# Will this change to a Trainium2 kernel pass its check?

The kernel runs 3 model parts in a row (nemotron, olmoe, olmo) on the 8 cores of one Trainium2 chip. It is written with Tile and Bass and kept as a source tree under src/, which a build step joins into one file. The check builds it, runs it in the instruction-level simulator with the race detector on, and compares the outputs with a reference. The source before the change passes.

## The change

~~~diff
--- a/src/common/norm.py
+++ b/src/common/norm.py
@@ -1,6 +1,7 @@
 from src.common.kinds import ACT
 BN_CHUNK = 512
 def inverse_root(P, out, mean_square, scale, eps):
-    P.nc.scalar.activation(out, mean_square, ACT.Ln, bias=P.consts.eps(eps)[0 : out.shape[0], :], scale=scale)
+    first = P.nc.scalar.activation(out, mean_square, ACT.Ln, bias=P.consts.eps(eps)[0 : out.shape[0], :], scale=scale)
     P.nc.scalar.activation(out, out, ACT.Exp, scale=-0.5)
+    return first
 
--- a/src/common/stream.py
+++ b/src/common/stream.py
@@ -4,7 +4,7 @@
 SLOT_BYTES = 8192
 N_SLOTS = 20
 RING_BYTES = SLOT_BYTES * N_SLOTS
-DEPTH = 8
+DEPTH = 4
 GATED = True
 DMA_INC = 16
 @dataclass
--- a/src/nemotron/plan.py
+++ b/src/nemotron/plan.py
@@ -3,7 +3,7 @@
 from src.common.stream import Load, runs
 from src.nemotron import config as c
 STAGES = ["n_intake", "n_attn", "n_oproj", "n_up", "n_down", "n_close"]
-QKV_CHUNK, O_CHUNK, UP_RUN = 6, 8, 384
+QKV_CHUNK, O_CHUNK, UP_CHUNK, UP_RUN = 6, 8, 3, 384
 def bufs():
     own, t = c.OWN_T, c.T
     return [
@@ -72,10 +72,10 @@
     o = ins["nemotron_w_o"].rearrange("(j p) c -> p j c", p=128)
     for i in range(c.KT // O_CHUNK):
         out.append(Load(f"n_o{i}", (O_CHUNK, c.OWN), [(lambda t: t[:], o[:, i * O_CHUNK : (i + 1) * O_CHUNK, :])]))
-    up = ins["nemotron_w_up"].rearrange("(j p) c -> p j c", p=128)
-    for i in range(N_CORES):
-        rows = up[:, i * c.OWN_T : (i + 1) * c.OWN_T, :]
-        out.append(runs(f"n_up{i}", rows, UP_RUN))
+    up = ins["nemotron_w_up"].rearrange("(r i p) c -> i p r c", p=128, i=c.OWN_T)
+    for i in range(c.OWN_T):
+        for k, r in enumerate(range(0, N_CORES, UP_CHUNK)):
+            out.append(runs(f"n_up{i}_{k}", up[i][:, r : min(r + UP_CHUNK, N_CORES), :], UP_RUN))
     down = ins["nemotron_w_down"].rearrange("(f p) c -> p f c", p=128)
     for i in range(N_CORES):
         out.append(Load(f"n_dn{i}", (c.FF_T, c.OWN), [(lambda t: t[:], down[:, :, i * c.OWN : (i + 1) * c.OWN])]))
--- a/src/nemotron/up.py
+++ b/src/nemotron/up.py
@@ -3,7 +3,7 @@
 from src.common.matmul import Group
 from src.common.stream import columns
 from src.nemotron import config as c
-from src.nemotron.plan import UP_RUN
+from src.nemotron.plan import UP_CHUNK, UP_RUN
 BANK = 3
 def groups(P):
     banks = [P.bank(BANK + n, (2, c.EXTRA), F32, f"n_up{n}") for n in range(-(-c.FF_T // 2))]
@@ -13,7 +13,7 @@
     xg = P.tile("n_xg")
     for r in range(N_CORES):
         last = i == c.OWN_T - 1 and r == N_CORES - 1
-        w = columns(P.stream.take(f"n_up{r}"), i, f, UP_RUN)
+        w = columns(P.stream.take(f"n_up{i}_{r // UP_CHUNK}"), r % UP_CHUNK, f, UP_RUN)
         ins = group.add(w, xg[:, i, r, :], last)
         P.kept.setdefault("n_up_first", ins)
 def start(P):
@@ -21,6 +21,7 @@
     for i in range(c.OWN_T - 1):
         for f in range(c.FF_T):
             contract(P, every[f], i, f)
+        release(P, i)
     return P.kept["n_up_first"]
 def finish(P):
     nc, every = P.nc, P.kept["n_up"]
@@ -33,8 +34,10 @@
         if f:
             square(P, f - 1)
     square(P, c.FF_T - 1)
-    for r in range(N_CORES):
-        P.stream.release(f"n_up{r}")
+    release(P, c.OWN_T - 1)
+def release(P, i):
+    for k in range(-(-N_CORES // UP_CHUNK)):
+        P.stream.release(f"n_up{i}_{k}")
 def square(P, f):
     t = P.tile("n_u")[:, f % 3, :]
     P.nc.scalar.activation(t, t, ACT.Relu, bias=P.tile("n_cc")[:, f, 1:2])
--- a/src/olmo/qkv.py
+++ b/src/olmo/qkv.py
@@ -13,22 +13,24 @@
     x = x[:].rearrange("p r i t -> p (r i) t")
     qk, v = P.bank(0, (2, c.OWN), F32, "o_qkps", lanes=c.B), P.bank(1, (c.OWN,), F32, "o_vps", lanes=c.B)
     gq, gv = Group(P, qk[:]), Group(P, v[:])
+    for g, part in ((gq, slice(0, 2)), (gv, slice(2, 3))):
+        for k in range(c.KT):
+            w = P.stream.take(f"o_qkv{k // QKV_CHUNK}")[:, k % QKV_CHUNK]
+            ins = g.add(x[:, k, :], w[:, part, :], k == c.KT - 1)
+            first = first or ins
+        if g is gq:
+            sums(P, qk)
     for i in range(c.KT // QKV_CHUNK):
-        w = P.stream.take(f"o_qkv{i}")
-        for jj in range(QKV_CHUNK):
-            k = i * QKV_CHUNK + jj
-            ins = gq.add(x[:, k, :], w[:, jj, 0:2, :], k == c.KT - 1)
-            first = first or ins
-            gv.add(x[:, k, :], w[:, jj, 2, :], k == c.KT - 1)
         P.stream.release(f"o_qkv{i}")
-    ssq = P.tile("o_ssq")
-    for i in range(2):
-        nc.scalar.activation(P.tile("o_junk")[:], qk[:, i, :], ACT.Square, accum_out=ssq[:, i : i + 1])
-    token_sums.rows_of_columns(P, P.tile("o_ssqr")[:], ssq[:], 3, "o_ssqps")
-    token_sums.send(P, P.tile("o_ssqs")[:], P.tile("o_ssqr")[:])
     nc.vector.tensor_tensor(P.tile("o_qg")[:].rearrange("p (s h) e -> p s (h e)", s=2), qk[:], P.tile("o_gbc")[:], ALU.mult)
     copy(P, P.tile("o_v")[:].rearrange("p h e -> p (h e)"), v[:], "act")
     return first
+def sums(P, qk):
+    ssq = P.tile("o_ssq")
+    for i in range(2):
+        P.nc.scalar.activation(P.tile("o_junk")[:], qk[:, i, :], ACT.Square, accum_out=ssq[:, i : i + 1])
+    token_sums.rows_of_columns(P, P.tile("o_ssqr")[:], ssq[:], 3, "o_ssqps")
+    token_sums.send(P, P.tile("o_ssqs")[:], P.tile("o_ssqr")[:])
 def finish(P):
     nc, tot, t1, cs = P.nc, P.tile("o_tot"), P.tile("o_t1"), P.tile("o_cs")
     turn(P, t1[:], P.tile("o_t2")[:], P.tile("o_qg")[:], cs[:, 0, :], cs[:, 1, :])
--- a/src/olmoe/attention.py
+++ b/src/olmoe/attention.py
@@ -12,7 +12,7 @@
     cs = P.tile("e_cs")
     turn(P, t1[:], P.tile("e_t2")[:], P.tile("e_qg")[:], cs[:, 0, :], cs[:, 1, :])
     total = token_sums.total_columns(P, P.tile("e_ssqs")[:], 2, 4, "e_totps")
-    inverse_root(P, tot[:], total, 1.0 / c.D, c.EPS)
+    first = inverse_root(P, tot[:], total, 1.0 / c.D, c.EPS)
     qkn, qkt = P.tile("e_qkn"), P.tile("e_qkt")
     ps = P.bank(2, (2 * c.HEADS, c.T), BF16, "e_qktps")
     for i in range(2):
@@ -21,6 +21,7 @@
         for h in range(i * c.HEADS, (i + 1) * c.HEADS):
             transpose(P, ps[:, h, :], qkn[:, h, :])
     copy(P, qkt[:], ps[:], "act")
+    return first
 def weights(P, h):
     nc, k, qkt = P.nc, P.consts, P.tile("e_qkt")
     ps = P.bank(3 + h, (c.T,), F32, f"e_sps{h}")
@@ -41,11 +42,12 @@
     Group(P, m[:]).add(v[:, h, :], pt[:, h, :], last=True)
     copy(P, out[:, h, :], m[:], ("act", "dve")[h])
 def run(P):
-    queries(P)
+    first = queries(P)
     mixed = P.tile("e_mix")
     for h in range(c.HEADS):
         weights(P, h)
     for h in range(c.HEADS):
         mix(P, h)
         P.exchange.gather(mixed[:, h], P.tile("e_mixs")[:, h, :], "R p t -> S p R t")
+    return first
 
--- a/src/olmoe/qkv.py
+++ b/src/olmoe/qkv.py
@@ -10,21 +10,24 @@
     nc, xg = P.nc, P.tile("e_xg")
     qk, v = P.bank(0, (2, c.OWN), F32, "e_qkps"), P.bank(1, (c.OWN,), F32, "e_vps")
     gq, gv = Group(P, qk[:]), Group(P, v[:])
-    for n, k in enumerate(c.ARRIVAL):
-        w, last = P.stream.take(f"e_qkv{k // QKV_CHUNK}")[:, k % QKV_CHUNK], n == c.KT - 1
-        ins = gq.add(xg[:, k, :], w[:, 0:2, :], last)
-        gv.add(xg[:, k, :], w[:, 2, :], last)
-        first = first or ins
+    for g, part in ((gq, slice(0, 2)), (gv, slice(2, 3))):
+        for n, k in enumerate(c.ARRIVAL):
+            w = P.stream.take(f"e_qkv{k // QKV_CHUNK}")[:, k % QKV_CHUNK]
+            ins = g.add(xg[:, k, :], w[:, part, :], n == c.KT - 1)
+            first = first or ins
+        if g is gq:
+            sums(P, qk)
     for i in range(c.KT // QKV_CHUNK):
         P.stream.release(f"e_qkv{i}")
+    qg = P.tile("e_qg")[:].rearrange("p (s h) e -> p s (h e)", s=2)
+    nc.vector.scalar_tensor_tensor(qg, qk[:], P.tile("e_rstd")[:, 0:1], P.tile("e_gbc")[:], ALU.mult, ALU.mult)
+    scaled(P, P.tile("e_v")[:].rearrange("p h e -> p (h e)"), v[:], P.tile("e_rstd")[:, 0:1], "act")
+    return first
+def sums(P, qk):
     intake.norm(P)
     rstd, ssq = P.tile("e_rstd")[:, 0:1], P.tile("e_ssq")
     for i in range(2):
-        nc.scalar.activation(P.tile("e_junk")[:], qk[:, i, :], ACT.Square, scale=rstd, accum_out=ssq[:, i : i + 1])
+        P.nc.scalar.activation(P.tile("e_junk")[:], qk[:, i, :], ACT.Square, scale=rstd, accum_out=ssq[:, i : i + 1])
     token_sums.rows_of_columns(P, P.tile("e_ssqr")[:], ssq[:], 4, "e_ssqps")
     token_sums.send(P, P.tile("e_ssqs")[:], P.tile("e_ssqr")[:])
-    qg = P.tile("e_qg")[:].rearrange("p (s h) e -> p s (h e)", s=2)
-    nc.vector.scalar_tensor_tensor(qg, qk[:], rstd, P.tile("e_gbc")[:], ALU.mult, ALU.mult)
-    scaled(P, P.tile("e_v")[:].rearrange("p h e -> p (h e)"), v[:], rstd, "act")
-    return first
 
--- a/src/schedule.py
+++ b/src/schedule.py
@@ -40,7 +40,7 @@
         bufs = [*consts.bufs(STAGES[0], STAGES[-1]), *n_plan.bufs(), *e_plan.bufs(), *o_plan.bufs()]
         P.arena = Arena(sbuf_pool, psum_pool, bufs, STAGES, RING_BYTES)
         P.exchange = Exchange(tc)
-        P.hbm = {f"y{i}": nc.dram_tensor(f"y{i}_all", list(outs[i].shape), BF16) for i in range(2)}
+        P.hbm = {f"y{i}": nc.dram_tensor(f"y{i}_all", list(outs[i].shape), BF16, addr_space="Shared") for i in range(2)}
         P.stream = Stream(tc, P.arena)
         P.stream.add(n_plan.loads(ins))
         P.stream.add(e_plan.loads(ins))
@@ -53,7 +53,7 @@
 def nemotron(P):
     enter, load, tile = P.arena.enter, P.stream.run, P.tile
     n_intake.load(P)
-    load("n_dn1")
+    load("n_dn0")
     P.consts = consts.Consts(P.nc, P.arena)
     n_tables.load(P)
     e_tables.load(P)
@@ -64,18 +64,19 @@
     P.exchange.open([tile("n_mix"), tile("n_xg"), tile("n_sts")], 3 + 3 + 1)
     n_attention.run(P)
     enter("n_oproj")
-    load("n_dn4", after=n_oproj.run(P))
+    load("n_dn3", after=n_oproj.run(P))
     n_stats.send(P)
     e_tables.run(P)
     o_tables.run(P)
     enter("n_up")
     load("e_qkv2", after=n_up.start(P))
+    load("e_u0_1")
     n_stats.spread(P)
     n_up.finish(P)
     enter("n_down")
     P.exchange.open([tile("n_yr"), tile("e_x")], 3 + 3)
     n_down.run(P)
-    load("e_u1_0")
+    load("e_u1_1")
     enter("n_close")
     n_close.run(P)
 def olmoe(P):
@@ -85,17 +86,16 @@
     n_close.natural(P)
     enter("e_qkv")
     P.exchange.open([*map(tile, ("e_ssqs", "e_mix", "e_xm", "e_mss")), P.hbm["y0"]], 1 + 2 + 2 + 1 + 1)
-    e_qkv.run(P)
-    load("e_u2_1")
+    load("e_u2_1", after=e_qkv.run(P))
     e_intake.own(P)
     enter("e_attn")
-    e_attention.run(P)
+    load("e_d1_1", after=e_attention.run(P))
     enter("e_oproj")
-    e_oproj.run(P)
-    load("e_u3_1")
+    load("e_u3_0", after=e_oproj.run(P))
     e_oproj.sums(P)
     enter("e_experts")
     first = e_experts.gate_up(P, 0)
+    load("e_u3_1", after=P.kept["e_first"])
     e_oproj.norm(P)
     n_close.send(P)
     e_experts.start(P, first)
~~~

## Review

The change reorders weight loads, cuts DEPTH from 8 to 4 in src/common/stream.py and splits the n_up loads. This read asks how src/common/stream.py places a load in the ring, what DEPTH gates, and what take, release and run wait on.

~~~text
$ cat -n src/common/stream.py | sed -n '1,80p'
1	from dataclasses import dataclass
2	from src.common.kinds import BF16
3	from src.common.order import wait_for
4	SLOT_BYTES = 8192
5	N_SLOTS = 20
6	RING_BYTES = SLOT_BYTES * N_SLOTS
7	DEPTH = 8
8	GATED = True
9	DMA_INC = 16
10	@dataclass
11	class Load:
12	    name: str
13	    free: tuple
14	    pieces: list
15	def runs(name, rows, run):
16	    n, cols = rows.shape[1:]
17	    return Load(name, (cols // run, n, run), [(lambda t: t[:], rows.rearrange("p n (g c) -> p g n c", c=run))])
18	def columns(tile, row, block, run):
19	    per = run // 128
20	    return tile[:, block // per, row, (block % per) * 128 : (block % per + 1) * 128]
21	class Stream:
22	    def __init__(self, tc, arena):
23	        self.tc, self.nc, self.arena = tc, tc.nc, arena
24	        self.loads, self.tiles, self.issued, self.freed = [], {}, 0, set()
25	        self.sems = [tc.alloc_semaphore(f"stream{i}") for i in range(DEPTH)]
26	    def add(self, loads):
27	        self.loads += loads
28	    def run(self, until, after=None):
29	        done, count = {}, [0] * DEPTH
30	        with self.tc.tile_critical(name=f"loads_{until}", done=done):
31	            if after is not None and GATED:
32	                wait_for(self.tc, self.tc.active_crit_inst, after, "the stream rests while the cores exchange")
33	            while not self.tiles or self.last != until:
34	                self._issue(done, count)
35	    @property
36	    def last(self):
37	        return self.loads[self.issued - 1].name
38	    def _issue(self, done, count):
39	        i = self.issued
40	        assert i < N_SLOTS or self.loads[i - N_SLOTS].name in self.freed, f"{self.loads[i].name}: its slot is in use"
41	        load, sem = self.loads[i], self.sems[i % DEPTH]
42	        if count[i % DEPTH]:
43	            self.nc.sync.wait_ge(sem, count[i % DEPTH])
44	        tile = self.arena.raw(f"w_{load.name}", load.free, BF16, (i % N_SLOTS) * SLOT_BYTES)
45	        for view, src in load.pieces:
46	            self.nc.sync.dma_start(out=view(tile), in_=src).then_inc(sem, DMA_INC)
47	            count[i % DEPTH] += DMA_INC
48	        done[(sem, count[i % DEPTH])] = [tile]
49	        self.tiles[load.name] = tile
50	        self.issued += 1
51	    def take(self, name):
52	        return self.tiles[name]
53	    def release(self, name):
54	        self.freed.add(name)
~~~

src/common/stream.py shows slot i % 20, semaphore i % DEPTH, counts that restart in each run, and an assertion at line 40 that load i-20 was released. This read asks in which order src/schedule.py issues loads.

~~~text
$ cat -n src/schedule.py | sed -n '1,80p'
1	from concourse import mybir
2	from src.common import consts
3	from src.common.arena import Arena, open_pools
4	from src.common.exchange import Exchange
5	from src.common.kinds import BF16
6	from src.common.program import Program
7	from src.common.stream import RING_BYTES, Stream
8	from src.nemotron import attention as n_attention
9	from src.nemotron import close as n_close
10	from src.nemotron import down as n_down
11	from src.nemotron import intake as n_intake
12	from src.nemotron import oproj as n_oproj
13	from src.nemotron import plan as n_plan
14	from src.nemotron import stats as n_stats
15	from src.nemotron import tables as n_tables
16	from src.nemotron import up as n_up
17	from src.olmo import attention as o_attention
18	from src.olmo import close as o_close
19	from src.olmo import keys as o_keys
20	from src.olmo import mlp as o_mlp
21	from src.olmo import oproj as o_oproj
22	from src.olmo import plan as o_plan
23	from src.olmo import qkv as o_qkv
24	from src.olmo import tables as o_tables
25	from src.olmoe import attention as e_attention
26	from src.olmoe import close as e_close
27	from src.olmoe import experts as e_experts
28	from src.olmoe import intake as e_intake
29	from src.olmoe import oproj as e_oproj
30	from src.olmoe import plan as e_plan
31	from src.olmoe import qkv as e_qkv
32	from src.olmoe import tables as e_tables
33	IN_ORDER = {mybir.EngineType.PE, mybir.EngineType.Activation, mybir.EngineType.DVE}
34	STAGES = [*n_plan.STAGES, *e_plan.STAGES, *o_plan.STAGES]
35	def build(tc, ins, outs):
36	    nc = tc.nc
37	    sbuf, psum = open_pools(tc)
38	    with sbuf as sbuf_pool, psum as psum_pool:
39	        P = Program(tc, nc, ins, outs)
40	        bufs = [*consts.bufs(STAGES[0], STAGES[-1]), *n_plan.bufs(), *e_plan.bufs(), *o_plan.bufs()]
41	        P.arena = Arena(sbuf_pool, psum_pool, bufs, STAGES, RING_BYTES)
42	        P.exchange = Exchange(tc)
43	        P.hbm = {f"y{i}": nc.dram_tensor(f"y{i}_all", list(outs[i].shape), BF16) for i in range(2)}
44	        P.stream = Stream(tc, P.arena)
45	        P.stream.add(n_plan.loads(ins))
46	        P.stream.add(e_plan.loads(ins))
47	        P.stream.add(o_plan.loads(ins))
48	        with tc.manual_schedule(engines=IN_ORDER):
49	            nemotron(P)
50	            olmoe(P)
51	            olmo(P)
52	        P.arena.finish()
53	def nemotron(P):
54	    enter, load, tile = P.arena.enter, P.stream.run, P.tile
55	    n_intake.load(P)
56	    load("n_dn1")
57	    P.consts = consts.Consts(P.nc, P.arena)
58	    n_tables.load(P)
59	    e_tables.load(P)
60	    o_tables.load(P)
61	    n_intake.run(P)
62	    enter("n_attn")
63	    n_tables.run(P)
64	    P.exchange.open([tile("n_mix"), tile("n_xg"), tile("n_sts")], 3 + 3 + 1)
65	    n_attention.run(P)
66	    enter("n_oproj")
67	    load("n_dn4", after=n_oproj.run(P))
68	    n_stats.send(P)
69	    e_tables.run(P)
70	    o_tables.run(P)
71	    enter("n_up")
72	    load("e_qkv2", after=n_up.start(P))
73	    n_stats.spread(P)
74	    n_up.finish(P)
75	    enter("n_down")
76	    P.exchange.open([tile("n_yr"), tile("e_x")], 3 + 3)
77	    n_down.run(P)
78	    load("e_u1_0")
79	    enter("n_close")
80	    n_close.run(P)
~~~

The order of the loads by index decides slots and the assertion at line 40 of src/common/stream.py. This read asks what loads src/nemotron/plan.py lists, with which chunk sizes, and in which order around n_up.

~~~text
$ cat -n src/nemotron/plan.py | sed -n '1,80p'
1	from src.common.arena import Buf
2	from src.common.kinds import BF16, F32, N_CORES
3	from src.common.stream import Load, runs
4	from src.nemotron import config as c
5	STAGES = ["n_intake", "n_attn", "n_oproj", "n_up", "n_down", "n_close"]
6	QKV_CHUNK, O_CHUNK, UP_RUN = 6, 8, 384
7	def bufs():
8	    own, t = c.OWN_T, c.T
9	    return [
10	        Buf("n_xa", (c.D,), BF16, "n_intake", "n_intake"),
11	        Buf("n_xb", (c.D,), BF16, "n_intake", "n_intake", c.TB),
12	        Buf("n_bn", (2, 6, 6), F32, "n_intake", "n_intake"),
13	        Buf("n_mv", (2, 4), F32, "n_intake", "n_intake"),
14	        Buf("n_diag", (2, 2, 128), F32, "n_intake", "n_intake"),
15	        Buf("n_mr1", (2, t), F32, "n_intake", "n_attn"),
16	        Buf("n_gb_raw", (2, c.KT), BF16, "n_intake", "n_intake"),
17	        Buf("n_gain", (c.KT,), F32, "n_intake", "n_intake"),
18	        Buf("n_xg1", (c.KT, c.EXTRA), BF16, "n_intake", "n_intake"),
19	        Buf("n_u1", (2, t), F32, "n_attn", "n_attn"),
20	        Buf("n_cc1", (5, 2), F32, "n_attn", "n_attn"),
21	        Buf("n_tab_a", (2, 128), BF16, "n_intake", "n_attn"),
22	        Buf("n_tab_b", (2, 128), BF16, "n_intake", "n_attn", c.TB),
23	        Buf("n_cos", (t,), BF16, "n_intake", "n_attn"),
24	        Buf("n_sin", (t,), BF16, "n_intake", "n_attn"),
25	        Buf("n_turn", (128,), BF16, "n_intake", "n_attn"),
26	        Buf("n_qk", (5, t), BF16, "n_attn", "n_attn"),
27	        Buf("n_v", (2, c.E), BF16, "n_attn", "n_attn"),
28	        Buf("n_t1", (2, t), F32, "n_attn", "n_attn"),
29	        Buf("n_t2", (2, t), F32, "n_attn", "n_attn"),
30	        Buf("n_qr", (4, t), BF16, "n_attn", "n_attn"),
31	        Buf("n_smax", (2, 3, 4), F32, "n_attn", "n_attn"),
32	        Buf("n_pa", (3, 128), BF16, "n_attn", "n_attn"),
33	        Buf("n_pb", (3, t), BF16, "n_attn", "n_attn", c.TB),
34	        Buf("n_pt0", (3, t), BF16, "n_attn", "n_attn"),
35	        Buf("n_pt1", (3, c.TB), BF16, "n_attn", "n_attn", c.TB),
36	        Buf("n_mixs", (3, t), BF16, "n_attn", "n_oproj"),
37	        Buf("n_mix", (3, N_CORES, t), BF16, "n_attn", "n_oproj"),
38	        Buf("n_own_a", (c.OWN,), BF16, "n_intake", "n_attn"),
39	        Buf("n_own_b", (c.OWN,), BF16, "n_intake", "n_attn", c.TB),
40	        Buf("n_xo", (own, t), BF16, "n_attn", "n_oproj"),
41	        Buf("n_xgo", (own, t), F32, "n_attn", "n_oproj"),
42	        Buf("n_rows", (128,), BF16, "n_intake", "n_attn", 2 * c.KT),
43	        Buf("n_rows_own", (128,), BF16, "n_intake", "n_attn", own),
44	        Buf("n_gmo", (own,), F32, "n_attn", "n_oproj"),
45	        Buf("n_x1", (own, t), F32, "n_oproj", "n_close"),
46	        Buf("n_sq", (own, t), F32, "n_oproj", "n_up"),
47	        Buf("n_xgs", (own, t), BF16, "n_oproj", "n_up"),
48	        Buf("n_xg", (own, N_CORES, c.EXTRA), BF16, "n_attn", "n_up"),
49	        Buf("n_st", (2, t), F32, "n_oproj", "n_up", 1),
50	        Buf("n_sts", (2, t), F32, "n_attn", "n_up", N_CORES),
51	        Buf("n_mean", (t,), F32, "n_oproj", "n_up"),
52	        Buf("n_nrstd", (t,), F32, "n_oproj", "n_up"),
53	        Buf("n_var", (t,), F32, "n_oproj", "n_up"),
54	        Buf("n_cc", (c.FF_T, 2), F32, "n_up", "n_up"),
55	        Buf("n_u", (3, t), F32, "n_up", "n_up"),
56	        Buf("n_hid", (c.FF_T, t), BF16, "n_up", "n_down"),
57	        Buf("n_ys", (own, N_CORES, t), BF16, "n_down", "n_close"),
58	        Buf("n_yr", (own, N_CORES, t), BF16, "n_down", "n_close"),
59	        Buf("n_y0", (own, t), BF16, "n_close", "e_intake"),
60	        Buf("n_y0n", (2, c.OWN), BF16, "n_close", "e_experts", 96),
61	    ]
62	def loads(ins):
63	    out = []
64	    q, k, v = (ins[f"nemotron_w_{n}"].rearrange("(p j) c -> p (j c)", j=c.KT) for n in "qkv")
65	    for i in range(c.KT // QKV_CHUNK):
66	        pieces, at = [], 0
67	        for src, cols in ((q, c.OWN), (k, c.E), (v, c.E)):
68	            n = QKV_CHUNK * cols
69	            pieces.append((lambda t, a=at, n=n: t[:, a : a + n], src[:, i * n : (i + 1) * n]))
70	            at += n
71	        out.append(Load(f"n_qkv{i}", (QKV_CHUNK * 640,), pieces))
72	    o = ins["nemotron_w_o"].rearrange("(j p) c -> p j c", p=128)
73	    for i in range(c.KT // O_CHUNK):
74	        out.append(Load(f"n_o{i}", (O_CHUNK, c.OWN), [(lambda t: t[:], o[:, i * O_CHUNK : (i + 1) * O_CHUNK, :])]))
75	    up = ins["nemotron_w_up"].rearrange("(j p) c -> p j c", p=128)
76	    for i in range(N_CORES):
77	        rows = up[:, i * c.OWN_T : (i + 1) * c.OWN_T, :]
78	        out.append(runs(f"n_up{i}", rows, UP_RUN))
79	    down = ins["nemotron_w_down"].rearrange("(f p) c -> p f c", p=128)
80	    for i in range(N_CORES):
~~~

The old n_up list has eight loads n_up0 to n_up7, one per source core; QKV_CHUNK is 6 and O_CHUNK 8. Chunk constants and dimensions decide how many loads each list has and how many bytes each takes. This grep asks where such constants are set in src/ and what their values are.

~~~text
$ grep -rnE '^([A-Z_0-9]+(, [A-Z_0-9]+)*) = |Load\(|runs\(' src
src/main.py:3:COLUMNS = (None, CORES)
src/main.py:4:ROWS = (CORES, None)
src/nemotron/intake.py:8:PER_GROUP = 4
src/nemotron/intake.py:9:GROUPS = c.KT // PER_GROUP
src/nemotron/config.py:1:T, D, HEADS_Q, E = 192, 3072, 3, 128
src/nemotron/config.py:2:KT = D // 128
src/nemotron/config.py:3:OWN = D // 8
src/nemotron/config.py:4:OWN_T = OWN // 128
src/nemotron/config.py:5:FF = 9216 // 8
src/nemotron/config.py:6:FF_T = FF // 128
src/nemotron/config.py:7:TA, TB = 128, 64
src/nemotron/config.py:8:HALF = 32
src/nemotron/config.py:9:SCALE = 0.088388348
src/nemotron/config.py:10:EPS = 1e-05
src/nemotron/config.py:11:EXTRA = T + 2
src/nemotron/close.py:6:NEXT_TOKENS = 128
src/nemotron/plan.py:5:STAGES = ["n_intake", "n_attn", "n_oproj", "n_up", "n_down", "n_close"]
src/nemotron/plan.py:6:QKV_CHUNK, O_CHUNK, UP_RUN = 6, 8, 384
src/nemotron/plan.py:71:        out.append(Load(f"n_qkv{i}", (QKV_CHUNK * 640,), pieces))
src/nemotron/plan.py:74:        out.append(Load(f"n_o{i}", (O_CHUNK, c.OWN), [(lambda t: t[:], o[:, i * O_CHUNK : (i + 1) * O_CHUNK, :])]))
src/nemotron/plan.py:78:        out.append(runs(f"n_up{i}", rows, UP_RUN))
src/nemotron/plan.py:81:        out.append(Load(f"n_dn{i}", (c.FF_T, c.OWN), [(lambda t: t[:], down[:, :, i * c.OWN : (i + 1) * c.OWN])]))
src/nemotron/up.py:7:BANK = 3
src/nemotron/attention.py:8:KEY = 3
src/schedule.py:33:IN_ORDER = {mybir.EngineType.PE, mybir.EngineType.Activation, mybir.EngineType.DVE}
src/schedule.py:34:STAGES = [*n_plan.STAGES, *e_plan.STAGES, *o_plan.STAGES]
src/common/norm.py:2:BN_CHUNK = 512
src/common/arena.py:4:SBUF_BYTES = 212_800
src/common/arena.py:5:ALIGN = 32
src/common/stream.py:4:SLOT_BYTES = 8192
src/common/stream.py:5:N_SLOTS = 20
src/common/stream.py:6:RING_BYTES = SLOT_BYTES * N_SLOTS
src/common/stream.py:7:DEPTH = 8
src/common/stream.py:8:GATED = True
src/common/stream.py:9:DMA_INC = 16
src/common/stream.py:15:def runs(name, rows, run):
src/common/stream.py:17:    return Load(name, (cols // run, n, run), [(lambda t: t[:], rows.rearrange("p n (g c) -> p g n c", c=run))])
src/common/kinds.py:2:BF16 = mybir.dt.bfloat16
src/common/kinds.py:3:F32 = mybir.dt.float32
src/common/kinds.py:4:ALU = mybir.AluOpType
(103 lines in all)
~~~

Nemotron has KT 24 and OWN_T 3, so the new list is 4 n_qkv, 3 n_o, 9 n_up and 8 n_dn loads, 24 against 23 before. The loads of the second model follow n_dn in index order, and the diff moves their run targets. This read asks which loads src/olmoe/plan.py lists and in which order.

~~~text
$ cat -n src/olmoe/plan.py | sed -n '1,80p'
1	from src.common.arena import Buf
2	from src.common.kinds import BF16, F32, N_CORES
3	from src.common.stream import Load, runs
4	from src.olmoe import config as c
5	STAGES = ["e_intake", "e_qkv", "e_attn", "e_oproj", "e_experts", "e_close"]
6	QKV_CHUNK, GU_CHUNK, DOWN_CHUNK, RUN = 4, 8, 2, 512
7	ROWS = c.KT + c.OWN_T
8	def bufs():
9	    t, own, e4 = c.T, c.OWN_T, 2 * c.HEADS
10	    return [
11	        Buf("e_rows", (128,), BF16, "n_intake", "n_oproj", ROWS),
12	        Buf("e_gains", (ROWS,), F32, "n_oproj", "e_oproj"),
13	        Buf("e_gqk", (2, c.OWN), BF16, "n_intake", "n_oproj", 1),
14	        Buf("e_gbc", (2, c.OWN), BF16, "n_oproj", "e_qkv"),
15	        Buf("e_cs", (2, c.HALF), BF16, "n_intake", "e_attn"),
16	        Buf("e_gates_raw", (c.EXPERTS,), BF16, "n_intake", "n_oproj"),
17	        Buf("e_gates", (c.EXPERTS,), F32, "n_oproj", "e_experts"),
18	        Buf("e_x", (N_CORES, 3, t), BF16, "n_down", "e_oproj"),
19	        Buf("e_own", (own, t), BF16, "e_qkv", "e_oproj"),
20	        Buf("e_sq", (c.KT, t), BF16, "e_intake", "e_qkv"),
21	        Buf("e_xg", (c.KT, t), BF16, "e_intake", "e_qkv"),
22	        Buf("e_rstd", (2,), F32, "e_intake", "e_qkv"),
23	        Buf("e_junk", (c.OWN,), BF16, "e_qkv", "e_qkv"),
24	        Buf("e_qg", (e4, t), F32, "e_qkv", "e_attn"),
25	        Buf("e_t1", (e4, t), F32, "e_qkv", "e_attn"),
26	        Buf("e_t2", (e4, t), F32, "e_qkv", "e_attn"),
27	        Buf("e_ssq", (2,), F32, "e_qkv", "e_attn"),
28	        Buf("e_ssqr", (t,), F32, "e_qkv", "e_attn", 2),
29	        Buf("e_ssqs", (t,), F32, "e_qkv", "e_attn", 2 * N_CORES),
30	        Buf("e_tot", (2,), F32, "e_attn", "e_attn"),
31	        Buf("e_qkn", (e4, t), BF16, "e_attn", "e_attn"),
32	        Buf("e_qkt", (e4, t), BF16, "e_attn", "e_attn"),
33	        Buf("e_v", (c.HEADS, c.E), BF16, "e_qkv", "e_attn"),
34	        Buf("e_smax", (c.HEADS, 4), F32, "e_attn", "e_attn"),
35	        Buf("e_p", (c.HEADS, t), BF16, "e_attn", "e_attn"),
36	        Buf("e_pt", (c.HEADS, t), BF16, "e_attn", "e_attn"),
37	        Buf("e_mixs", (c.HEADS, t), BF16, "e_attn", "e_oproj"),
38	        Buf("e_mix", (c.HEADS, N_CORES, t), BF16, "e_qkv", "e_oproj"),
39	        Buf("e_x1", (own, t), F32, "e_oproj", "e_close"),
40	        Buf("e_x1sq", (own, t), F32, "e_oproj", "e_experts"),
41	        Buf("e_xgs", (own, t), BF16, "e_oproj", "e_experts"),
42	        Buf("e_xm", (own, N_CORES, t), BF16, "e_qkv", "e_experts"),
43	        Buf("e_ms", (t,), F32, "e_oproj", "e_experts", 1),
44	        Buf("e_mss", (t,), F32, "e_qkv", "e_experts", N_CORES),
45	        Buf("e_rstd2", (2,), F32, "e_oproj", "e_experts"),
46	        Buf("e_c", (c.EXPERTS,), F32, "e_oproj", "e_experts"),
47	        Buf("e_silu", (2, c.F), F32, "e_experts", "e_experts"),
48	        Buf("e_hid", (2, c.F), BF16, "e_experts", "e_experts"),
49	        Buf("e_hidt", (2, c.F_T, t), BF16, "e_experts", "e_experts"),
50	        Buf("e_ys", (c.D,), BF16, "e_experts", "e_close"),
51	        Buf("e_yr", (N_CORES, c.OWN), BF16, "e_experts", "e_close"),
52	        Buf("e_y1", (own, t), BF16, "e_close", "o_qkv"),
53	        Buf("e_y1n", (c.OWN,), BF16, "e_close", "o_attn"),
54	    ]
55	def loads(ins):
56	    out = []
57	    rows = {n: ins[f"olmoe_w_{n}"].rearrange("(j p) c -> p j c", p=128) for n in "qkvo"}
58	    for i in range(c.KT // QKV_CHUNK):
59	        s = slice(i * QKV_CHUNK, (i + 1) * QKV_CHUNK)
60	        out.append(Load(f"e_qkv{i}", (QKV_CHUNK, 3, c.OWN), [
61	            (lambda t: t[:, :, 0, :], rows["q"][:, s, :]),
62	            (lambda t: t[:, :, 1, :], rows["k"][:, s, :]),
63	            (lambda t: t[:, :, 2, :], rows["v"][:, s, :]),
64	        ]))
65	    out.append(Load("e_o", (c.KT, c.OWN), [(lambda t: t[:], rows["o"])]))
66	    for e in range(c.EXPERTS):
67	        out += gate_up(ins, e)
68	        out += down(ins, e - 1) if e else []
69	    return out + down(ins, c.EXPERTS - 1)
70	def gate_up(ins, e):
71	    out = []
72	    gate, up = (ins[f"olmoe_w_{n}"][e].rearrange("(j p) f -> p j f", p=128) for n in ("gate", "up"))
73	    for i in range(c.KT // GU_CHUNK):
74	        s = slice(i * GU_CHUNK, (i + 1) * GU_CHUNK)
75	        out += [runs(f"e_g{e}_{i}", gate[:, s, :], RUN), runs(f"e_u{e}_{i}", up[:, s, :], RUN)]
76	    return out
77	def down(ins, e):
78	    rows = ins["olmoe_w_down"][e].rearrange("(f p) d -> p f d", p=128)
79	    chunks = [slice(i, i + DOWN_CHUNK) for i in range(0, c.F_T, DOWN_CHUNK)]
80	    return [runs(f"e_d{e}_{i}", rows[:, s, :], RUN) for i, s in enumerate(chunks)]
~~~

The n_up loads stay in the first run, while some of the e_qkv, e_u and e_d loads are now issued in other runs. This grep asks where each stream load is taken and released over src/, which sets the assertion on reused slots.

~~~text
$ grep -rnE 'stream\.(take|release)|_first|KT =|EXPERTS|F_T =|^D, |^T, |F, |GU_CHUNK' src
src/nemotron/down.py:11:            w = P.stream.take(f"n_dn{s}")
src/nemotron/down.py:17:        P.stream.release(f"n_dn{s}")
src/nemotron/config.py:1:T, D, HEADS_Q, E = 192, 3072, 3, 128
src/nemotron/config.py:2:KT = D // 128
src/nemotron/config.py:6:FF_T = FF // 128
src/nemotron/up.py:16:        w = columns(P.stream.take(f"n_up{r}"), i, f, UP_RUN)
src/nemotron/up.py:18:        P.kept.setdefault("n_up_first", ins)
src/nemotron/up.py:24:    return P.kept["n_up_first"]
src/nemotron/up.py:37:        P.stream.release(f"n_up{r}")
src/nemotron/qkv.py:18:        w = P.stream.take(f"n_qkv{j // QKV_CHUNK}")
src/nemotron/qkv.py:22:            P.stream.release(f"n_qkv{j // QKV_CHUNK}")
src/nemotron/oproj.py:15:            w = P.stream.take(f"n_o{j // O_CHUNK}")
src/nemotron/oproj.py:25:        P.stream.release(f"n_o{n}")
src/olmoe/experts.py:6:from src.olmoe.plan import DOWN_CHUNK, GU_CHUNK, RUN
src/olmoe/experts.py:13:        i, jj, last = k // GU_CHUNK, k % GU_CHUNK, n == c.KT - 1
src/olmoe/experts.py:15:        ins = g.add(x, P.stream.take(f"e_g{e}_{i}")[:, :, jj, :], last)
src/olmoe/experts.py:16:        u.add(x, P.stream.take(f"e_u{e}_{i}")[:, :, jj, :], last)
src/olmoe/experts.py:17:        P.kept.setdefault("e_first", ins)
src/olmoe/experts.py:18:    for i in range(c.KT // GU_CHUNK):
src/olmoe/experts.py:19:        P.stream.release(f"e_g{e}_{i}")
src/olmoe/experts.py:20:        P.stream.release(f"e_u{e}_{i}")
src/olmoe/experts.py:35:        w = P.stream.take(f"e_d{e}_{f // DOWN_CHUNK}")
src/olmoe/experts.py:37:            last = e == c.EXPERTS - 1 and f == c.F_T - 1
src/olmoe/experts.py:40:            P.stream.release(f"e_d{e}_{f // DOWN_CHUNK}")
src/olmoe/experts.py:52:    down(P, c.EXPERTS - 1)
src/olmoe/config.py:1:T, D, E = 128, 2048, 128
src/olmoe/config.py:3:KT = D // 128
src/olmoe/config.py:6:EXPERTS = 4
src/olmoe/config.py:8:F_T = F // 128
src/olmoe/plan.py:6:QKV_CHUNK, GU_CHUNK, DOWN_CHUNK, RUN = 4, 8, 2, 512
src/olmoe/plan.py:16:        Buf("e_gates_raw", (c.EXPERTS,), BF16, "n_intake", "n_oproj"),
src/olmoe/plan.py:17:        Buf("e_gates", (c.EXPERTS,), F32, "n_oproj", "e_experts"),
src/olmoe/plan.py:46:        Buf("e_c", (c.EXPERTS,), F32, "e_oproj", "e_experts"),
src/olmoe/plan.py:66:    for e in range(c.EXPERTS):
src/olmoe/plan.py:69:    return out + down(ins, c.EXPERTS - 1)
src/olmoe/plan.py:73:    for i in range(c.KT // GU_CHUNK):
src/olmoe/plan.py:74:        s = slice(i * GU_CHUNK, (i + 1) * GU_CHUNK)
src/olmoe/qkv.py:14:        w, last = P.stream.take(f"e_qkv{k // QKV_CHUNK}")[:, k % QKV_CHUNK], n == c.KT - 1
src/olmoe/qkv.py:19:        P.stream.release(f"e_qkv{i}")
src/olmoe/oproj.py:8:    nc, mixed, w, first = P.nc, P.tile("e_mix"), P.stream.take("e_o"), None
(64 lines in all)
~~~

The meaning of done= and of Shared DRAM matters for the change. This grep asks which pages of docs speak of addr_space Shared and of semaphores given to tile_critical, and what those lines say.

~~~text
$ grep -rnE 'addr_space|Shared|done=' docs
(library or docs, not printed)
~~~

That grep pointed to docs/trainium-docs/programming-models/02-tile.md lines 118 to 160. This read asks how a section with done= shares semaphores and what rule two sections on one semaphore must follow.

~~~text
$ cat -n docs/trainium-docs/programming-models/02-tile.md | sed -n '116,170p'
(library or docs, not printed)
~~~

Values in done= count from the section's entry. src/common/exchange.py was imported by src/schedule.py; this read asks how open and gather use the exchanged tiles.

~~~text
$ cat -n src/common/exchange.py | sed -n '1,80p'
1	from src.common.kinds import N_CORES
2	GROUPS = [list(range(N_CORES))]
3	def whole(t):
4	    return t[tuple(slice(None) for _ in t.shape)]
5	class Exchange:
6	    def __init__(self, tc):
7	        self.tc, self.block, self.handle, self.used = tc, None, None, 0
8	    def open(self, outs, pieces):
9	        self.close()
10	        self.block = self.tc.collective(replica_groups=GROUPS, shared_outs=[whole(t) for t in outs], sems=pieces)
11	        self.handle, self.used, self.pieces = self.block.__enter__(), 0, pieces
12	    def close(self):
13	        if self.block:
14	            assert self.used == self.pieces, (self.used, self.pieces)
15	            self.block.__exit__(None, None, None)
16	            self.block = None
17	    def _slot(self):
18	        self.used += 1
19	        return self.handle.sems[self.used - 1]
20	    def gather(self, dst, src, pattern):
21	        slot = self._slot()
22	        inc = self.handle.remote_dma_broadcast_einops(dst, src, remote_sem=slot, repeat=pattern)
23	        return self.handle.wait_inc(slot, inc, acquire=[dst])
24	    def scatter(self, dst, src, pattern):
25	        slot = self._slot()
26	        inc = self.handle.remote_dma_broadcast_einops(dst, src, remote_sem=slot, rearrange=pattern)
27	        return self.handle.wait_inc(slot, inc, acquire=[dst])
~~~

The change also gives the y0 and y1 DRAM tensors addr_space Shared. Shared DRAM matters where the y tensors are read and written. This grep asks which lines of src/ use P.hbm, dram_tensor, wait_for or the methods of the exchange.

~~~text
$ grep -rnE 'hbm|dram_tensor|exchange\.|wait_for' src
src/nemotron/down.py:15:        P.exchange.scatter(yr[:, i], ys[:, i], "R p S t -> S p R t")
src/nemotron/stats.py:15:    P.exchange.gather(every[:], mine[:], "R p k t -> S (R p) k t")
src/nemotron/close.py:15:        P.exchange.gather(x[:, :, i, :], y0[:, i, 0 : NEXT_TOKENS], "R p t -> S p R t")
src/nemotron/close.py:24:    dst = P.hbm["y0"][:, :].rearrange("(h p) (r e) -> p r h e", h=2, r=N_CORES)
src/nemotron/close.py:25:    P.exchange.gather(dst, P.tile("n_y0n")[:], "R p h e -> S p R h e")
src/nemotron/close.py:27:    P.nc.sync.dma_start(out=P.outs[0][:, :], in_=P.hbm["y0"][:, :])
src/nemotron/attention.py:63:        P.exchange.gather(mixed[:, h], P.tile("n_mixs")[:, h, :], "R p t -> S p R t")
src/nemotron/oproj.py:23:                P.exchange.gather(dst[:, i, :, 0 : c.T], xs[:, i, :], "R p t -> S p R t")
src/schedule.py:43:        P.hbm = {f"y{i}": nc.dram_tensor(f"y{i}_all", list(outs[i].shape), BF16) for i in range(2)}
src/schedule.py:64:    P.exchange.open([tile("n_mix"), tile("n_xg"), tile("n_sts")], 3 + 3 + 1)
src/schedule.py:76:    P.exchange.open([tile("n_yr"), tile("e_x")], 3 + 3)
src/schedule.py:87:    P.exchange.open([*map(tile, ("e_ssqs", "e_mix", "e_xm", "e_mss")), P.hbm["y0"]], 1 + 2 + 2 + 1 + 1)
src/schedule.py:102:    P.exchange.open([*map(tile, ("e_yr", "o_x", "o_ssqs", "o_mix", "o_yall")), P.hbm["y1"]], 6)
src/schedule.py:135:    P.exchange.open([tile("o_yr"), tile("o_outg")], 2)
src/schedule.py:141:    P.exchange.close()
src/common/stream.py:3:from src.common.order import wait_for
src/common/stream.py:32:                wait_for(self.tc, self.tc.active_crit_inst, after, "the stream rests while the cores exchange")
src/common/kinds.py:7:CORES = ("core_a", "core_b", "hbm")
src/common/order.py:4:def wait_for(tc, inst, earlier, why):
src/common/program.py:12:    hbm: dict = field(default_factory=dict)
src/common/token_sums.py:10:    P.exchange.gather(every, rows, "R k t -> S (k R) t")
src/olmoe/experts.py:58:    P.exchange.scatter(P.tile("e_yr")[:], send, "R p S f -> S p R f")
src/olmoe/close.py:16:    P.exchange.gather(P.tile("o_x")[:], y1[:, :, 0 : NEXT_TOKENS], "R p i t -> S p R i t")
src/olmoe/close.py:24:    dst = P.hbm["y1"][:, :].rearrange("t (r e) -> t r e", r=N_CORES)
src/olmoe/close.py:25:    P.exchange.gather(dst, P.tile("e_y1n")[:], "R t e -> S t R e")
src/olmoe/close.py:27:    P.nc.sync.dma_start(out=P.outs[1][:, :], in_=P.hbm["y1"][:, :])
src/olmoe/attention.py:50:        P.exchange.gather(mixed[:, h], P.tile("e_mixs")[:, h, :], "R p t -> S p R t")
src/olmoe/oproj.py:22:                P.exchange.gather(dst[:, i], xs[:, i, :], "R p t -> S p R t")
src/olmo/mlp.py:40:    P.exchange.scatter(flat(P.tile("o_yr")), flat(ys), "R p S n -> S p R n")
src/olmo/close.py:29:    P.exchange.gather(every[:], nat[:], "R p e -> S p R e")
src/olmo/attention.py:50:    P.exchange.gather(P.tile("o_mix")[:], out[:], "R p h b -> S p R h b")
src/olmo/oproj.py:17:    P.exchange.gather(P.tile("o_yall")[:], P.tile("o_y")[:], "R p i b -> S p R i b")
~~~

src/ gathers into P.hbm y0 and y1 in src/nemotron/close.py lines 24-27 and src/olmoe/close.py lines 24-27, and reads them on sync. Shared means memory of a core pair, and a send into memory that a pair of cores shares may land twice. Which lines of lib/concourse say what the pair's two copies do in Shared DRAM?

~~~text
$ grep -rnE 'def remote_dma_broadcast_einops\(|written twice|(both|two) (siblings|cores).*(write|land|same)|strict_dest`|once per pair|sibling'"'"'s (copy|write|leg)|pair_write|In[a-z]* Shared HBM' lib/concourse
(library or docs, not printed)
~~~

The grep pointed to lib/concourse/bass_interp_rust.pyi lines 576 and 619. This read asks what pair_write_number means there.

~~~text
$ cat -n lib/concourse/bass_interp_rust.pyi | sed -n '565,640p'
(library or docs, not printed)
~~~

lib/concourse/bass_interp_rust.pyi lines 618 to 625 say that when a sender writes to HBM held in common by an even core and the odd core after it, and the write adds to a semaphore with one id on either core of this pair, the sender gives the write a number; each of the two cores then has a landing and an add of its own, which carry that number. Left open are src/common/matmul.py, src/olmoe/oproj.py and the PSUM banks of intake.norm. Does the changed kernel pass the check?

## Verdict

1. Ring slots: n_up grows from 8 to 9 loads, at indexes 7 to 15, so n_dn takes 16 to 23 and e_qkv 24 to 27. Load e_u0_1 is index 32 and needs index 12, n_up1_2, released: n_up.start now releases rows 0 and 1. Index 36, e_u1_1, needs 16, n_dn0, released in src/nemotron/down.py line 17. Index 44, e_d1_1, likely needs 24, e_qkv0. The assertion at src/common/stream.py line 40 should hold; the release of e_o was not read.
2. DEPTH 4: the Tile page says that a semaphore listed in done= is counted on over the sections until the context closes, and that an increment, unless it comes from another core, is held until the count of the section before is complete, so waits likely stay exact.
3. n_up rows: old row r*3+i of the source equals new index (r, i), so the products are the same.
4. The v product after the sums: qk is in bank 0, v in bank 1, e_ssqps likely in bank 4. PE keeps program order. The old code also held v live during the sums. The [p,1,n] operand and the banks of intake.norm remain open.
5. Gates: each run that is given after= waits for an instruction traced before it, whose loads were issued earlier; the runs to n_dn0, e_u0_1 and e_u1_1 have no such gate. No cycle was found.
6. Shared y0 and y1 weigh most: both cores of a pair receive the same bytes. By the simulator stub, a sender's write to a pair's common buffer in HBM has one number for its two landings, provided that it adds to a semaphore with one id on either core of the pair. Likely no race.

Forecast: passes.

## The check

~~~text
tile_stack_nemotron_olmoe_olmo.py: 46 modules, 1672 lines
Relative error of output 0 in the simulator: 4.856e-03
Relative error of output 1 in the simulator: 5.571e-03
Relative error of output 2 in the simulator: 7.283e-03
1 passed
~~~

## What the pass rests on

The check passed with relative errors of 4.856e-03, 5.571e-03 and 7.283e-03. With DEPTH 4 a run of more than four loads puts several on one semaphore, and lines 42 and 43 of src/common/stream.py make SP wait for the earlier count. Which error, if any, does the check give without that wait?

The wait_ge in Stream._issue lets SP start a load only after the earlier load on the same semaphore in that run has landed in full. With DEPTH 4, the first run of 17 loads uses each semaphore at least four times. Without the wait, increments of load i and of load i+4 can mix, so the value listed in done= for load i no longer proves that its tile has landed. The reader's wait for that value can then be met by other increments.

~~~diff
--- a/src/common/stream.py
+++ b/src/common/stream.py
@@ -39,8 +39,6 @@
         i = self.issued
         assert i < N_SLOTS or self.loads[i - N_SLOTS].name in self.freed, f"{self.loads[i].name}: its slot is in use"
         load, sem = self.loads[i], self.sems[i % DEPTH]
-        if count[i % DEPTH]:
-            self.nc.sync.wait_ge(sem, count[i % DEPTH])
         tile = self.arena.raw(f"w_{load.name}", load.free, BF16, (i % N_SLOTS) * SLOT_BYTES)
         for view, src in load.pieces:
             self.nc.sync.dma_start(out=view(tile), in_=src).then_inc(sem, DMA_INC)
~~~

The check should likely end in a SemaphoreRace from the race detector on a stream semaphore, since a reader's wait for one load can be met by increments of a later load on that semaphore in the same run.

~~~text
tile_stack_nemotron_olmoe_olmo.py: 46 modules, 1670 lines
E   concourse.bass_interp.WorkerRaceCondition: Worker process crashed during simulation: 1 (exit code 1), 2 (exit code 1), 3 (exit code 1), 4 (exit code 1), 5 (exit code 1), 6 (exit code 1), 7 (exit code 1), 8 (exit code 1)
E   Worker 1 raised bass_rust.SemaphoreRace: SP (I-128) increments semaphore 101:stream0 from 48 to 64 and is not ordered after PE (I-3781)'s wait for it >= 48, which can be met by SP (I-112) (incremented it to 16), SP (I-113) (incremented it to 32), SP (I-114) (incremented it to 48) and also by SP (I-113) (incremented it to 32), SP (I-114) (incremented it to 48) and this update: on hardware the wait may pass after either.
E   (The other workers' errors are in this exception's `raised`, and on stderr.)
1 failed
~~~

## Why

The changed kernel passed with lines 42 and 43 of src/common/stream.py, which make SP wait for a semaphore's count so far in the run before it issues another load on it. With DEPTH at 4, the first run of 17 loads puts at least four loads on each stream semaphore. Without the wait the check failed with SemaphoreRace: SP's increment of stream0 from 48 to 64 was not ordered after PE's wait for 48, which two sets of increments could meet. The checks isolate this wait alone, not the n_up releases, the Shared y0 and y1, the moved sums or the smaller DEPTH. In these checks, loads sharing a stream semaphore within one Stream.run held while SP waited for the earlier count before each further load, and failed when that wait was removed.

Read before the verdict: src/common/stream.py:1-80, src/schedule.py:1-80, src/nemotron/plan.py:1-80, src/olmoe/plan.py:1-80, docs/trainium-docs/programming-models/02-tile.md:116-170, src/common/exchange.py:1-80, lib/concourse/bass_interp_rust.pyi:565-640.
